# Will this change to a Trainium2 kernel pass its check?

The kernel runs 4 model parts in a row (deberta, vae, musicgen, opt350) on the 8 cores of one Trainium2 chip. It is written with Tile and Bass and kept as a source tree under src/, which a build step joins into one file. The check builds it, runs it in the instruction-level simulator with the race detector on, and compares the outputs with a reference. The source before the change passes.

## The change

~~~diff
--- a/src/schedule.py
+++ b/src/schedule.py
@@ -63,10 +63,11 @@
         embed.keys_of_memory(k, m)
         k.stream.hold(e.norms[1].got[:])
         opt350.load(k, o, "q", "k", "v", "o")
-    def fourth():
-        k.stream.hold(e.got_v[:])
+    def third():
+        opt_attention.turn_keys(k, o)
+        k.stream.hold(e.got_x[:])
         opt350.load(k, o, "up")
-    return first, second, lambda: opt_attention.turn_keys(k, o), fourth
+    return first, second, third
 def last_stores(k, m, e, only):
     vae_attention.store_output(k, e, only)
     musicgen.store_output(k, m)
--- a/src/vae/attention.py
+++ b/src/vae/attention.py
@@ -3,6 +3,7 @@
 from src.vae import groupnorm
 from src.vae.config import KB, MINE, SCALE
 ALU, ACT = mybir.AluOpType, mybir.ActivationFunctionType
+ONE, TWO = (0, 1, 5, 6), (2, 3, 4, 7)
 def block(m):
     return slice(128 * m, 128 * m + 128)
 def spread_out(k, s, w, h, ready, banks):
@@ -14,93 +15,87 @@
             if a == KB - 1:
                 s.pe.up(mm)
     return [s.pe.n - KB + 1 + m for m in range(KB)]
-def keep_biased(k, s, out, banks, bias, at):
+def keep(k, s, out, banks, at, scale=None, bias=None):
     steps = []
     for m in range(KB):
-        ps, b = k.arena.bank(banks[m])[:, 0:MINE], k.vp.col(bias, m)
+        ps = k.arena.bank(banks[m])[:, 0:MINE]
+        a, b = (t[:, m:m + 1] if t is not None else None for t in (scale, bias))
         e = s.act if m % 2 == 0 else s.dve
         e.after(s.pe, at[m])
         if m % 2 == 0:
-            e.up(k.nc.scalar.activation(out[:, m, :], ps, ACT.Identity, bias=b))
+            more = {key: value for key, value in (("scale", a), ("bias", b)) if value is not None}
+            e.up(k.nc.scalar.activation(out[:, m, :], ps, ACT.Identity, **more))
+        elif a is None or b is None:
+            e.up(k.nc.vector.tensor_scalar(out[:, m, :], ps, b if a is None else a, None, ALU.add if a is None else ALU.mult))
         else:
-            e.up(k.nc.vector.tensor_scalar(out[:, m, :], ps, b, None, ALU.add))
+            e.up(k.nc.vector.tensor_scalar(out[:, m, :], ps, a, b, ALU.mult, ALU.add))
         steps.append((e, e.n))
     return steps
-def keys(k, v, half):
+def turn_weights(k, v):
+    nc = k.nc
+    with k.sections.open("v_turn_weights") as s:
+        for half, (bank, e) in enumerate(((0, s.act), (1, s.dve))):
+            ps = k.arena.bank_bf(bank).rearrange("p (m c) -> p m c", m=2)
+            for m in range(2):
+                for a in range(KB):
+                    mm = nc.tensor.transpose(ps[:, m, block(a)], v.w["k"][:, a, block(2 * half + m)], k.consts.eye[:])
+            e.after(s.pe, s.pe.up(mm))
+            copy = nc.scalar.copy if half == 0 else nc.vector.tensor_copy
+            e.up(copy(v.w_kT[:, 2 * half:2 * half + 2, :], ps))
+            e.last(v.w_kT, k.arena.psum)
+        s.pe.last(v.w["k"], k.consts.eye, k.arena.psum)
+def query(k, v):
     nc, g, psum = k.nc, v.norms[2], k.arena.psum
-    with k.sections.open(f"v_keys{half}") as s:
+    with k.sections.open("v_query") as s:
+        keep_warm(k, 6, 4)
+        done = groupnorm.combine(k, s, v, 2, k.vp.span("g_at", KB), k.vp.span("b_at", KB))
+        keep_warm(k, 6, 8)
         ready = []
-        if half == 0:
-            keep_warm(k, 6, 4)
-            done = groupnorm.combine(k, s, v, 2, k.vp.span("g_at", KB), k.vp.span("b_at", KB))
-            keep_warm(k, 6, 8)
-            for b in range(KB):
-                a, c = g.a[:, b:b + 1], g.b[:, b:b + 1]
-                e = s.act if b % 2 == 0 else s.dve
-                e.after(s.dve, done)
-                if b % 2 == 0:
-                    e.up(nc.scalar.activation(v.h3[:, b, :], v.x1[:, b, :], ACT.Identity, bias=c, scale=a))
-                else:
-                    e.up(nc.vector.tensor_scalar(v.h3[:, b, :], v.x1[:, b, :], a, c, ALU.mult, ALU.add))
-                ready.append((e, e.n))
-        for a in range(KB):
-            if ready:
-                s.pe.after(*ready[a])
-            for m in (2 * half, 2 * half + 1):
-                mm = nc.tensor.matmul(k.arena.bank(m)[:, 0:MINE], v.w["k"][:, a, block(m)], v.h3[:, a, :], start=a == 0, stop=a == KB - 1)
-                if a == KB - 1:
-                    s.pe.up(mm)
-        for i, e in enumerate((s.act, s.dve)):
-            m = 2 * half + i
-            ps, b = k.arena.bank(m)[:, 0:MINE], k.vp.col("b_k", m)
-            e.after(s.pe, s.pe.n - 1 + i)
-            if i == 0:
-                e.up(nc.scalar.activation(v.kT[half][:, i, :], ps, ACT.Identity, bias=b))
+        for b in range(KB):
+            a, c = g.a[:, b:b + 1], g.b[:, b:b + 1]
+            e = s.act if b % 2 == 0 else s.dve
+            e.after(s.dve, done)
+            if b % 2 == 0:
+                e.up(nc.scalar.activation(v.h3[:, b, :], v.x1[:, b, :], ACT.Identity, bias=c, scale=a))
             else:
-                e.up(nc.vector.tensor_scalar(v.kT[half][:, i, :], ps, b, None, ALU.add))
-        s.pe.last(v.w["k"], v.h3, psum)
-        s.act.last(v.kT[half], k.vp.cols, psum)
-        s.dve.last(v.kT[half], k.vp.cols, psum)
-        if half == 0:
-            s.pe.last(g.sums, k.consts.all32, k.consts.eye)
-            s.act.last(v.x1, v.h3, g.a, g.b)
-            groupnorm.combined(s, g, v.x1, v.h3)
-def values(k, v):
-    nc = k.nc
-    with k.sections.open("v_values") as s:
-        for a in range(KB):
-            mm = nc.tensor.matmul(k.arena.bank(4), v.h3[:, a, :], v.w["v"][:, a, :], start=a == 0, stop=a == KB - 1)
-        s.act.after(s.pe, s.pe.up(mm))
-        s.act.up(nc.scalar.copy(v.v[:, 0:256], k.arena.bank(4)[:, 0:256]))
-        s.act.up(nc.scalar.copy(v.v[:, 256:512], k.arena.bank(4)[:, 256:512]))
-        s.pe.last(v.h3, v.w["v"], k.arena.psum)
-        s.act.last(v.v, k.arena.psum)
-def queries(k, v):
-    with k.sections.open("v_queries") as s:
-        at = spread_out(k, s, v.w["q"], v.h3, None, range(KB))
-        keep_biased(k, s, v.q, range(KB), "b_q", at)
-        s.pe.up(keep_warm(k, 7, 3))
-        s.pe.last(v.h3, v.w["q"], k.consts.eye, k.arena.psum)
-        for e in (s.act, s.dve):
-            e.last(v.q, k.vp.cols, k.arena.psum)
+                e.up(nc.vector.tensor_scalar(v.h3[:, b, :], v.x1[:, b, :], a, c, ALU.mult, ALU.add))
+            ready.append((e, e.n))
+        at = spread_out(k, s, v.w["q"], v.h3, ready, range(KB))
+        ready = keep(k, s, v.q, range(KB), at, bias=k.vp.span("b_q", KB))
+        at = spread_out(k, s, v.w_kT, v.q, ready, (4, 5, 6, 7))
+        keep(k, s, v.qk, (4, 5, 6, 7), at, scale=g.a)
+        s.pe.last(v.w["q"], v.w_kT, v.h3, v.q, g.sums, k.consts.all32, k.consts.eye, psum)
+        s.act.last(v.x1, v.h3, v.q, v.qk, g.b, k.vp.cols, psum)
+        groupnorm.combined(s, g, v.x1, v.h3, v.q, v.qk, k.vp.cols, psum)
+        s.act.last(g.a)
+def turn_x(k, s, v, first, banks):
+    nc, steps = k.nc, []
+    for i, (bank, e) in enumerate(zip(banks, (s.act, s.dve))):
+        ps = k.arena.bank_bf(bank).rearrange("p (r c) -> p r c", r=2)
+        for r in range(2):
+            for c in range(KB):
+                mm = nc.tensor.transpose(ps[:, r, block(c)], v.got_x[:, first + 2 * i + r, c, :], k.consts.eye[:])
+        e.after(s.pe, s.pe.up(mm))
+        copy = nc.scalar.copy if i == 0 else nc.vector.tensor_copy
+        steps.append((e, e.up(copy(v.xr[:, first + 2 * i:first + 2 * i + 2, :], ps))))
+    return steps
 def attend(k, v):
     nc, bank, psum = k.nc, k.arena.bank, k.arena.psum
     with k.sections.open("v_attend") as s:
         pe, act, dve = s.pe, s.act, s.dve
         top, neg, total, inv = (v.top[:, j:j + 1] for j in range(4))
-        for n, c in ((0, 0), (0, 1), (1, 0), (1, 1)):
-            out = bank(5 + n).rearrange("p (r t) -> p r t", t=MINE)
-            nc.tensor.matmul(out, v.q[:, c, :], v.got_k[0][:, 4 * n:4 * n + 4, c, :], start=c == 0, stop=False)
+        turned = turn_x(k, s, v, 0, (0, 1))
         for n, t in ((0, top), (1, inv)):
             out = bank(5 + n).rearrange("p (r t) -> p r t", t=MINE)
-            for c in (2, 3):
-                mm = nc.tensor.matmul(out, v.q[:, c, :], v.got_k[1][:, 4 * n:4 * n + 4, c - 2, :], start=False, stop=c == 3)
+            for c in range(KB):
+                mm = nc.tensor.matmul(out, v.qk[:, c, :], v.got_x[:, 4 * n:4 * n + 4, c, :], start=c == 0, stop=c == KB - 1)
             dve.after(pe, pe.up(mm))
             dve.up(nc.vector.tensor_reduce(t, bank(5 + n), mybir.AxisListType.X, ALU.max))
-        keep_warm(k, 0, 9)
         dve.after(dve)
         act.after(dve, dve.up(nc.vector.tensor_scalar(neg, top, inv, -SCALE, ALU.max, ALU.mult)))
-        dve.after(act, act.up(nc.scalar.activation(v.p[:], bank(5, 2), ACT.Exp, bias=neg, scale=SCALE, accum_out=total)))
+        exp = act.up(nc.scalar.activation(v.p[:], bank(5, 2), ACT.Exp, bias=neg, scale=SCALE, accum_out=total))
+        turned += turn_x(k, s, v, 4, (2, 3))
+        dve.after(act, exp)
         dve.up(nc.vector.reciprocal(inv, total))
         dve.after(dve)
         for half, b in ((0, 4), (1, 7)):
@@ -110,36 +105,42 @@
             for r in range(4):
                 mm = nc.tensor.transpose(ps[:, r, :], cols[:, block(r)], k.consts.eye[:])
             pe.up(mm)
+        at = pe.n
         for half, b, e in ((0, 4, dve), (1, 7, act)):
-            e.after(pe, pe.n - 1 + half)
+            e.after(pe, at - 1 + half)
             ps = k.arena.bank_bf(b)[:, 0:512].rearrange("p (a t) -> p a t", t=MINE)
             copy = nc.vector.tensor_copy if half == 0 else nc.scalar.copy
             e.up(copy(v.pT[:, 4 * half:4 * half + 4, :], ps))
+        pe.after(*turned[1])
         for r in range(8):
+            pe.after(*turned[r // 2])
             if r % 4 == 0:
                 pe.after(dve if r == 0 else act)
             for m in range(KB):
-                mm = nc.tensor.matmul(bank(m)[:, 0:MINE], v.got_v[:, r, block(m)], v.pT[:, r, :], start=r == 0, stop=r == 7)
+                mm = nc.tensor.matmul(bank(ONE[m])[:, 0:MINE], v.xr[:, r, block(m)], v.pT[:, r, :], start=r == 0, stop=r == 7)
                 if r == 7:
                     pe.up(mm)
-        ready = keep_biased(k, s, v.mix, range(KB), "b_v", [pe.n - KB + 1 + m for m in range(KB)])
-        at = spread_out(k, s, v.w["o"], v.mix, ready, range(4, 8))
+        g, last_four = v.norms[2], [pe.n - KB + 1 + m for m in range(KB)]
+        ready = keep(k, s, v.h3, ONE, last_four, scale=g.a, bias=g.b)
+        at = spread_out(k, s, v.w["v"], v.h3, ready, TWO)
+        ready = keep(k, s, v.mix, TWO, at, bias=k.vp.span("b_v", KB))
+        at = spread_out(k, s, v.w["o"], v.mix, ready, ONE)
         for m in range(KB):
             dve.after(pe, at[m])
-            out = nc.vector.scalar_tensor_tensor(v.y1T[:, m, :], bank(4 + m)[:, 0:MINE], k.vp.col("b_o", m), v.x1[:, m, :], ALU.add, ALU.add)
+            out = nc.vector.scalar_tensor_tensor(v.y1T[:, m, :], bank(ONE[m])[:, 0:MINE], k.vp.col("b_o", m), v.x1[:, m, :], ALU.add, ALU.add)
             pe.after(dve, dve.up(out))
-            mm = nc.tensor.transpose(k.arena.bank_bf(0)[:, block(m)], v.y1T[:, m, :], k.consts.eye[:])
+            mm = nc.tensor.transpose(k.arena.bank_bf(2)[:, block(m)], v.y1T[:, m, :], k.consts.eye[:])
         whole = pe.up(mm)
         for m in range(KB):
-            mm = nc.tensor.transpose(k.arena.bank_bf(1)[0:64, block(m)], v.y1T[:, m, 1:MINE:2], k.consts.eye[:])
+            mm = nc.tensor.transpose(k.arena.bank_bf(3)[0:64, block(m)], v.y1T[:, m, 1:MINE:2], k.consts.eye[:])
         act.after(pe, pe.up(mm))
-        act.up(nc.scalar.copy(v.odd[:], k.arena.bank_bf(1)[0:64, 0:512]))
+        act.up(nc.scalar.copy(v.odd[:], k.arena.bank_bf(3)[0:64, 0:512]))
         act.last(v.odd)
         act.after(pe, whole)
-        act.up(nc.scalar.copy(v.y1[:], k.arena.bank_bf(0)[:, 0:512]))
-        pe.last(v.q, *v.got_k, v.got_v, v.p, v.pT, v.mix, v.w["o"], v.y1T, k.consts.eye, psum)
-        act.last(v.p, v.top, v.pT, v.mix, v.y1, k.vp.cols, psum)
-        dve.last(v.p, v.top, v.pT, v.mix, v.x1, v.y1T, k.vp.cols, psum)
+        act.up(nc.scalar.copy(v.y1[:], k.arena.bank_bf(2)[:, 0:512]))
+        pe.last(v.qk, v.got_x, v.xr, v.p, v.pT, v.h3, v.mix, v.w["v"], v.w["o"], v.y1T, k.consts.eye, psum)
+        act.last(v.p, v.top, v.pT, v.xr, v.h3, v.mix, v.y1, g.a, g.b, k.vp.cols, psum)
+        dve.last(v.p, v.top, v.pT, v.xr, v.h3, v.mix, v.x1, v.y1T, g.a, g.b, k.vp.cols, psum)
 def home(v):
     return v.home[:], lambda rank: v.home[:, rank, :], v.y1[:]
 def store_output(k, v, only):
--- a/src/vae/conv.py
+++ b/src/vae/conv.py
@@ -81,8 +81,11 @@
         s.dve.after(s.pe)
         s.act.after(s.dve, s.dve.up(k.nc.vector.scalar_tensor_tensor(
             pair(v.x1[:, m, :]), pair(ps), k.vp.col("b_c2c", m), x[:, m], ALU.add, ALU.add, accum_out=g.pay[:, m:m + 1])))
+        s.pool.after(s.dve)
         s.act.up(k.nc.scalar.activation(v.junk[:, 0, m, :], v.x1[:, m, :], ACT.Square, accum_out=g.pay[:, KB + m:KB + m + 1]))
+        s.pool.up(k.nc.gpsimd.tensor_copy(v.x1b[:, m, :], v.x1[:, m, :]))
     def finish(s):
+        s.pool.last(v.x1, v.x1b)
         s.act.last(v.y, v.x1, v.junk, g.pay)
         s.dve.last(y0T, v.x1, g.pay)
     convolve(k, v, 1, runs(v.y[:]), keep, finish)
--- a/src/vae/layer.py
+++ b/src/vae/layer.py
@@ -11,7 +11,7 @@
             k.stream.rows(v.w[n], k.ins["vae_w_" + n][:, :])
 def run(k, v, y0T, beside):
     got = [g.got for g in v.norms]
-    with Exchange(k, [got[0][:], got[1][:], got[2][:], v.got_k[0][:], v.got_k[1][:], v.got_v[:], v.rows[:]], 7) as x:
+    with Exchange(k, [got[0][:], got[1][:], got[2][:], v.got_x[:], v.rows[:]], 5) as x:
         conv.prepare(k, v)
         conv.first_stats(k, v, y0T)
         x.gather(0, got[0][:], v.norms[0].pay[:])
@@ -22,15 +22,10 @@
         beside[1]()
         conv.second(k, v, y0T)
         x.gather(2, got[2][:, :, 0:STATS], v.norms[2].pay[:, 0:STATS])
+        x.gather(3, v.got_x[:].rearrange("p r b t -> p r (b t)"), v.x1b[:].rearrange("p b t -> p (b t)"))
+        attention.turn_weights(k, v)
         beside[2]()
-        for half in range(2):
-            attention.keys(k, v, half)
-            mine, all_ = v.kT[half][:].rearrange("p b t -> p (b t)"), v.got_k[half][:].rearrange("p r b t -> p r (b t)")
-            x.gather(3 + 3 * half, all_, mine, hold=half == 1)
-        attention.values(k, v)
-        x.gather(4, v.got_v[:], v.v[:])
-        beside[3]()
-        attention.queries(k, v)
+        attention.query(k, v)
         attention.attend(k, v)
-        x.hand_over(5, v.rows[:], v.odd[:])
+        x.hand_over(4, v.rows[:], v.odd[:])
 
--- a/src/vae/plan.py
+++ b/src/vae/plan.py
@@ -16,9 +16,10 @@
         self.w_c = [at(f"v_w_c{i}", [128, 3, KB, DIM], BF, o + 12_288 * i) for i in range(2)]
         o += 24_576
         self.w = {n: at(f"v_w_{n}", [128, KB, DIM], BF, o + 4_096 * i) for i, n in enumerate("qkvo")}
+        self.w_kT = at("v_w_kT", [128, KB, DIM], BF, VAE_WEIGHTS)
         o = VAE_WORK
-        self.got_k = [at(f"v_got_k{i}", [128, 8, 2, MINE], BF, o + 4_096 * i) for i in range(2)]
-        self.got_v = at("v_got_v", [128, 8, DIM], BF, o + 8_192)
+        self.got_x = at("v_got_x", [128, 8, KB, MINE], BF, o)
+        self.xr = at("v_xr", [128, 8, DIM], BF, o + 8_192)
         o += 16_384
         self.norms = [Norm(at, n, o + 1_088 * n) for n in range(3)]
         o += 3_264
@@ -35,8 +36,8 @@
         self.q = at("v_q", [128, KB, MINE], BF, o)
         self.h3 = at("v_h3", [128, KB, MINE], BF, o + 1_024)
         o += 2_208
-        self.kT = [at(f"v_kT{i}", [128, 2, MINE], BF, o + 512 * i) for i in range(2)]
-        self.v = at("v_v", [128, DIM], BF, o + 1_024)
+        self.x1b = at("v_x1b", [128, KB, MINE], BF, o)
+        self.qk = at("v_qk", [128, KB, MINE], BF, o + 1_024)
         self.junk = at("v_junk", [128, 2, KB, MINE], BF, o + 2_048)
         self.p = at("v_p", [128, 8 * MINE], BF, o + 2_048)
         self.pT = at("v_pT", [128, 8, MINE], BF, o + 4_096)
~~~

## Review

The diff replaces the key and value gathers of the VAE attention by one gather of x1b, adds v.w_kT at VAE_WEIGHTS, puts xr on the bytes of got_v, and moves work between sections. Question: which tiles lie at VAE_WEIGHTS and around x1b, qk, junk and p in src/vae/plan.py?

~~~text
$ cat -n src/vae/plan.py | sed -n '1,60p'
1	from src.common.arena import BF, F32
2	from src.common.map import EDGES, HOME_1, VAE_WEIGHTS, VAE_WORK
3	from src.vae.config import DIM, KB, MINE, PAY, RUN
4	class Norm:
5	    def __init__(self, at, n, o):
6	        self.pay = at(f"v_pay{n}", [128, PAY], F32, o)
7	        self.got = at(f"v_got{n}", [128, 8, PAY], F32, o + 128)
8	        self.sums = at(f"v_sums{n}", [128, 2 * KB], F32, o + 896)
9	        self.mean = at(f"v_mean{n}", [128, 2, KB], F32, o + 928)
10	        self.t = at(f"v_t{n}", [128, 3, KB], F32, o + 960)
11	        self.a = at(f"v_a{n}", [128, KB], F32, o + 1_024)
12	        self.b = at(f"v_b{n}", [128, KB], F32, o + 1_056)
13	class Plan:
14	    def __init__(self, arena):
15	        at, o = arena.place, VAE_WEIGHTS
16	        self.w_c = [at(f"v_w_c{i}", [128, 3, KB, DIM], BF, o + 12_288 * i) for i in range(2)]
17	        o += 24_576
18	        self.w = {n: at(f"v_w_{n}", [128, KB, DIM], BF, o + 4_096 * i) for i, n in enumerate("qkvo")}
19	        o = VAE_WORK
20	        self.got_k = [at(f"v_got_k{i}", [128, 8, 2, MINE], BF, o + 4_096 * i) for i in range(2)]
21	        self.got_v = at("v_got_v", [128, 8, DIM], BF, o + 8_192)
22	        o += 16_384
23	        self.norms = [Norm(at, n, o + 1_088 * n) for n in range(3)]
24	        o += 3_264
25	        self.h = at("v_h", [128, KB, 2, RUN + 2], BF, o)
26	        self.y = at("v_y", [128, KB, MINE], F32, o + 1_056)
27	        self.x1 = at("v_x1", [128, KB, MINE], F32, o + 3_104)
28	        o += 5_152
29	        self.edge = at("v_edge", [128, 4, 32], F32, EDGES)
30	        self.picked = at("v_picked", [128, KB, 4, 32], F32, o)
31	        self.ends = at("v_ends", [128, KB, 4], F32, o + 2_048)
32	        self.valid = at("v_valid", [128, 4], F32, o + 2_112)
33	        self.b_time = at("v_b_time", [128, KB], F32, o + 2_144)
34	        self.top = at("v_top", [128, 4], F32, o + 2_176)
35	        self.q = at("v_q", [128, KB, MINE], BF, o)
36	        self.h3 = at("v_h3", [128, KB, MINE], BF, o + 1_024)
37	        o += 2_208
38	        self.kT = [at(f"v_kT{i}", [128, 2, MINE], BF, o + 512 * i) for i in range(2)]
39	        self.v = at("v_v", [128, DIM], BF, o + 1_024)
40	        self.junk = at("v_junk", [128, 2, KB, MINE], BF, o + 2_048)
41	        self.p = at("v_p", [128, 8 * MINE], BF, o + 2_048)
42	        self.pT = at("v_pT", [128, 8, MINE], BF, o + 4_096)
43	        self.mix = at("v_mix", [128, KB, MINE], BF, o + 6_144)
44	        self.y1T = at("v_y1T", [128, KB, MINE], BF, o + 7_168)
45	        self.y1 = at("v_y1", [128, DIM], BF, o + 2_048)
46	        self.odd = at("v_odd", [64, DIM], BF, o + 3_072)
47	        self.rows = at("v_rows", [128, DIM], BF, o + 8_192)
48	        self.home = at("v_home", [MINE, 8, DIM], BF, HOME_1)
~~~

src/vae/plan.py lines 15 to 18 show v.w_c[0] at VAE_WEIGHTS, where v.w_kT would lie. Question for src/vae/conv.py: which section does convolve open, how do keep and finish run in it, and does its section have a pool engine for the new x1b copy?

~~~text
$ cat -n src/vae/conv.py | sed -n '1,80p'
1	from concourse import mybir
2	from src.common import tables
3	from src.common.warm import keep_warm
4	from src.vae import edges, groupnorm
5	from src.vae.config import KB, MINE, RUN
6	ALU, ACT = mybir.AluOpType, mybir.ActivationFunctionType
7	def runs(t):
8	    return t.rearrange("p b (u t) -> p b u t", u=2)
9	def tokens(y0T):
10	    return y0T[:, 0:KB, :].rearrange("p b (h t) -> p b h t", h=2)[:, :, :, 16:80]
11	def first_stats(k, v, y0T):
12	    nc, x, g = k.nc, tokens(y0T), v.norms[0]
13	    junk = v.junk[:].rearrange("p i b (u t) -> p i b u t", u=2)
14	    with k.sections.open("v_stats") as s:
15	        for b in range(KB):
16	            s.act.up(nc.scalar.activation(junk[:, 0, b], x[:, b], ACT.Identity, accum_out=g.pay[:, b:b + 1]))
17	            s.dve.up(nc.vector.tensor_tensor_reduce(junk[:, 1, b], x[:, b], x[:, b], 1.0, 0.0, ALU.mult, ALU.add, g.pay[:, KB + b:KB + b + 1]))
18	        edges.put(k, s, g, x)
19	        for e in (s.act, s.dve):
20	            e.last(y0T, g.pay, v.junk)
21	        s.pool.last(y0T, g.pay)
22	def prepare(k, v):
23	    nc = k.nc
24	    nc.vector.tensor_tensor(v.b_time[:], k.vp.span("b_c1c", KB), k.vp.span("time", KB), ALU.add)
25	    nc.vector.tensor_reduce(v.valid[:], v.edge[:], mybir.AxisListType.X, ALU.add)
26	def convolve(k, v, n, src, keep, finish):
27	    nc, g = k.nc, v.norms[n]
28	    gain, bias = (k.vp.span(name + "_r" + str(n + 1), KB) for name in ("g", "b"))
29	    with k.sections.open(f"v_conv{n}") as s:
30	        pe, act, dve = s.pe, s.act, s.dve
31	        keep_warm(k, 6, 10 if n == 0 else 5)
32	        edges.mask(k, s.pool, v, g, (0, 1), nc.gpsimd)
33	        done = groupnorm.combine(k, s, v, n, gain, bias)
34	        edges.pick(k, s, v, g)
35	        act.after(dve, done)
36	        own = []
37	        for b in range(KB):
38	            out = v.h[:, b, :, 1:RUN + 1]
39	            own.append(act.up(nc.scalar.activation(out, src[:, b], ACT.Silu, bias=g.b[:, b:b + 1], scale=g.a[:, b:b + 1])))
40	            if b == 1:
41	                ends = edges.activate(k, s, v, g)
42	        def step(m, j, a, start, stop):
43	            ps = k.arena.bank(m)[:, 0:MINE]
44	            return nc.tensor.matmul(ps, v.w_c[n][:, j, a, 128 * m:128 * m + 128], v.h[:, a, :, j:j + RUN], start=start, stop=stop)
45	        if n == 1:
46	            tables.load(k, tables.LN_EXP)
47	        keep_warm(k, 6, 8)
48	        for a in range(KB):
49	            pe.after(act, own[a])
50	            for m in range(KB):
51	                step(m, 1, a, a == 0, False)
52	        pe.after(dve, ends)
53	        for m in range(KB):
54	            for a in range(KB):
55	                for j in (0, 2):
56	                    mm = step(m, j, a, False, a == KB - 1 and j == 2)
57	            pe.up(mm)
58	            keep(s, m, k.arena.bank(m)[:, 0:MINE])
59	        s.pe.last(v.w_c[n], v.h, g.sums, k.consts.all32, k.consts.eye, k.arena.psum)
60	        s.pool.last(g.got, v.edge, v.picked)
61	        s.act.last(v.h, v.ends, g.a, g.b)
62	        groupnorm.combined(s, g, v.edge, v.picked, v.ends, v.valid, v.h, k.vp.cols, k.arena.psum)
63	        finish(s)
64	def first(k, v, y0T):
65	    g = v.norms[1]
66	    def keep(s, m, ps):
67	        s.act.after(s.pe)
68	        s.dve.after(s.act, s.act.up(k.nc.scalar.activation(v.y[:, m, :], ps, ACT.Identity, bias=v.b_time[:, m:m + 1], accum_out=g.pay[:, m:m + 1])))
69	        s.dve.up(k.nc.vector.tensor_tensor_reduce(v.junk[:, 1, m, :], v.y[:, m, :], v.y[:, m, :], 1.0, 0.0, ALU.mult, ALU.add, g.pay[:, KB + m:KB + m + 1]))
70	    def finish(s):
71	        s.pool.after(s.act)
72	        edges.put(k, s, g, runs(v.y[:]))
73	        s.pool.last(v.y, g.pay)
74	        s.act.last(y0T, v.y, v.b_time, g.pay, k.arena.psum)
75	        s.dve.last(v.y, v.junk, g.pay)
76	    convolve(k, v, 0, tokens(y0T), keep, finish)
77	def second(k, v, y0T):
78	    g, x = v.norms[2], tokens(y0T)
79	    def keep(s, m, ps):
80	        pair = lambda t: t.rearrange("p (u t) -> p u t", u=2)
~~~

src/vae/conv.py has s.pool in convolve. Hazards: w_kT bytes shared with other tiles, the gathers, stream holds, psum banks, and the x1b write order. The diff turns four beside steps into three in src/schedule.py, and a stream hold now names got_x. Question: in src/schedule.py, what runs in the steps beside the VAE layer, and in which order are loads issued?

~~~text
$ cat -n src/schedule.py | sed -n '1,80p'
1	from contextlib import ExitStack
2	from src.common import tables
3	from src.common.arena import Arena
4	from src.common.consts import Consts
5	from src.common.map import PARAMS
6	from src.common.params import Params
7	from src.common.section import Sections
8	from src.common.stream import Stream
9	from src.common.warm import keep_warm
10	from src.deberta import ffn
11	from src.deberta import layer as deberta
12	from src.deberta import load as deberta_load
13	from src.deberta.config import VECTORS as DEBERTA_VECTORS
14	from src.deberta.plan import Plan as DebertaPlan
15	from src.musicgen import embed, mlp
16	from src.musicgen import layer as musicgen
17	from src.musicgen.config import VECTORS as MUSICGEN_VECTORS
18	from src.musicgen.plan import Plan as MusicgenPlan
19	from src.opt350 import attention as opt_attention
20	from src.opt350 import layer as opt350
21	from src.opt350.config import VECTORS as OPT_VECTORS
22	from src.opt350.plan import Plan as OptPlan
23	from src.vae import attention as vae_attention
24	from src.vae import edges
25	from src.vae import layer as vae
26	from src.vae.config import VECTORS as VAE_VECTORS
27	from src.vae.plan import Plan as VaePlan
28	class Kernel:
29	    def __init__(self, tc, ins, outs, stack):
30	        self.tc, self.nc, self.ins, self.outs = tc, tc.nc, ins, outs
31	        self.arena = Arena(tc, stack)
32	        self.consts = Consts(self.nc, self.arena, 0)
33	        self.sections = Sections(tc, self.nc)
34	        self.stream = Stream(tc, self.nc.sync, "stream", 12)
35	        self.start = Stream(tc, self.nc.scalar, "start", 2)
36	        self.side = Stream(tc, self.nc.gpsimd, "side", 4)
37	    def read_index(self):
38	        self.parity_v = self.nc.vector.partition_id() % 2
39	        self.rank_g = self.nc.gpsimd.partition_id()
40	        self.parity_g = self.rank_g % 2
41	def params(k, layer, prefix, names, slot):
42	    vectors = [(n, k.ins[prefix + n] if n != "time" else k.ins[prefix + n][0, :]) for n in names]
43	    return Params(k, layer, vectors, PARAMS + 512 * slot, k.side)
44	def after_norm(k, m, e):
45	    musicgen.load(k, m, "mem", "co", "up")
46	    edges.load(k, e)
47	    k.consts.load_rest(k.side)
48	    k.vp = params(k, "v", "vae_", VAE_VECTORS, 1)
49	    k.mp = params(k, "m", "musicgen_", MUSICGEN_VECTORS, 2)
50	    k.op = params(k, "o", "opt350_", OPT_VECTORS, 3)
51	def between(k, m, o):
52	    musicgen.load(k, m, "down")
53	    opt350.load(k, o, "k_past")
54	    k.consts.cast()
55	    for p in (k.vp, k.mp, k.op):
56	        p.turn(7)
57	def beside_vae(k, d, e, m, o):
58	    def first():
59	        ffn.turn_back(k, d)
60	        k.stream.hold(e.norms[0].got[:])
61	        opt350.load(k, o, "v_past")
62	    def second():
63	        embed.keys_of_memory(k, m)
64	        k.stream.hold(e.norms[1].got[:])
65	        opt350.load(k, o, "q", "k", "v", "o")
66	    def fourth():
67	        k.stream.hold(e.got_v[:])
68	        opt350.load(k, o, "up")
69	    return first, second, lambda: opt_attention.turn_keys(k, o), fourth
70	def last_stores(k, m, e, only):
71	    vae_attention.store_output(k, e, only)
72	    musicgen.store_output(k, m)
73	def run(tc, ins, outs):
74	    with ExitStack() as stack:
75	        stack.enter_context(tc.manual_schedule())
76	        k = Kernel(tc, ins, outs, stack)
77	        nc = k.nc
78	        d, e, m, o = DebertaPlan(k.arena), VaePlan(k.arena), MusicgenPlan(k.arena), OptPlan(k.arena)
79	        k.read_index()
80	        k.consts.load_eye(k.start)
~~~

No result so far shows the calls in src/vae/layer.py or its Exchange. Question: how does src/vae/layer.py order its gathers, its sections and the beside steps, and which weights does it load through the stream?

~~~text
$ cat -n src/vae/layer.py | sed -n '1,40p'
1	from src.common import tables
2	from src.common.exchange import Exchange
3	from src.vae import attention, conv, edges
4	from src.vae.config import STATS
5	def load(k, v, *names):
6	    for n in names:
7	        if n in ("c1", "c2"):
8	            w = v.w_c[n == "c2"]
9	            k.stream.load(w, (w[:], k.ins["vae_w_" + n][:, :, :].rearrange("j (a p) c -> p j a c", p=128)))
10	        else:
11	            k.stream.rows(v.w[n], k.ins["vae_w_" + n][:, :])
12	def run(k, v, y0T, beside):
13	    got = [g.got for g in v.norms]
14	    with Exchange(k, [got[0][:], got[1][:], got[2][:], v.got_k[0][:], v.got_k[1][:], v.got_v[:], v.rows[:]], 7) as x:
15	        conv.prepare(k, v)
16	        conv.first_stats(k, v, y0T)
17	        x.gather(0, got[0][:], v.norms[0].pay[:])
18	        tables.load(k, tables.SILU)
19	        beside[0]()
20	        conv.first(k, v, y0T)
21	        x.gather(1, got[1][:], v.norms[1].pay[:])
22	        beside[1]()
23	        conv.second(k, v, y0T)
24	        x.gather(2, got[2][:, :, 0:STATS], v.norms[2].pay[:, 0:STATS])
25	        beside[2]()
26	        for half in range(2):
27	            attention.keys(k, v, half)
28	            mine, all_ = v.kT[half][:].rearrange("p b t -> p (b t)"), v.got_k[half][:].rearrange("p r b t -> p r (b t)")
29	            x.gather(3 + 3 * half, all_, mine, hold=half == 1)
30	        attention.values(k, v)
31	        x.gather(4, v.got_v[:], v.v[:])
32	        beside[3]()
33	        attention.queries(k, v)
34	        attention.attend(k, v)
35	        x.hand_over(5, v.rows[:], v.odd[:])
~~~

src/schedule.py lines 58 to 68 issue loads of v_past, then q, k, v and o, then up beside the VAE layer. Question: does src/common/map.py put any other region on the VAE_WEIGHTS bytes, where w_kT would lie?

~~~text
$ cat -n src/common/map.py | sed -n '1,60p'
1	PARAMS = 5_376
2	EDGES = 7_424
3	VAE_WEIGHTS = 7_936
4	MUSICGEN_WORK = VAE_WEIGHTS
5	OPT_WORK = 33_408
6	DEBERTA_UP = VAE_WEIGHTS + 40_960
7	OPT_WEIGHTS = DEBERTA_UP
8	MUSICGEN_DOWN = OPT_WEIGHTS + 16_384
9	DEBERTA_DOWN = DEBERTA_UP + 36_864
10	VAE_WORK = DEBERTA_DOWN
11	DEBERTA_TOKENS = DEBERTA_DOWN + 36_864
12	OPT_DOWN = DEBERTA_TOKENS
13	OPT_TURNED = DEBERTA_TOKENS + 8_192
14	HOME_1 = DEBERTA_TOKENS + 18_432
15	DEBERTA_HEADS = DEBERTA_TOKENS + 30_720
16	MUSICGEN_WEIGHTS = DEBERTA_HEADS
~~~

src/vae/layer.py imports Exchange from src/common/exchange.py and passes 7 as its third argument, which the change makes 5. Question: how do the figure, the gather numbers 3, 4 and 6, the hand_over number 5 and hold reach the semaphores and waits?

~~~text
$ cat -n src/common/exchange.py | sed -n '1,80p'
1	from concourse import bass, mybir
2	from concourse.libnrt import PhysicalAddress, get_dma_mask_from_physical, logical_to_physical_core_id
3	GROUPS = [list(range(8))]
4	NODES = 256
5	BY_SENDER = "R p c -> S p R c"
6	class Exchange:
7	    def __init__(self, k, outs, sems):
8	        self.k = k
9	        self.collective = k.tc.collective(replica_groups=GROUPS, shared_outs=outs, sems=sems)
10	    def __enter__(self):
11	        self.cc = self.collective.__enter__()
12	        return self
13	    def __exit__(self, *error):
14	        return self.collective.__exit__(*error)
15	    def send(self, i, out, in_, **pattern):
16	        return self.cc.remote_dma_broadcast_einops(out, in_, remote_sem=self.cc.sems[i], **pattern)
17	    def wait(self, i, inc, out, hold=False):
18	        self.cc.wait_inc(self.cc.sems[i], inc, acquire=[out], block_collective=hold)
19	    def gather(self, i, out, in_, pattern=BY_SENDER, hold=False):
20	        self.wait(i, self.send(i, out, in_, repeat=pattern), out, hold)
21	    def scatter(self, i, out, in_, pattern, **sizes):
22	        self.wait(i, self.send(i, out, in_, rearrange=pattern, sizes=sizes or None), out)
23	    def arms(self):
24	        return self.k.tc.SwitchCoreId([mybir.EngineType.Pool], n=NODES)
25	    def hand_over(self, i, out, in_):
26	        for arm in self.arms():
27	            rank = arm.logical % 8
28	            if rank < 2:
29	                there = out[64 * rank:64 * rank + 64]
30	                self.cc.remote_dma_fused([transfer(there, in_, self.cc.sems[i], **to) for to in every_core(arm)])
31	        self.cc.wait_inc(self.cc.sems[i], 2 * 2, acquire=[out])
32	    def collect(self, i, homes):
33	        for arm in self.arms():
34	            rank = arm.logical % 8
35	            for j, (_, slot, source) in enumerate(homes):
36	                self.cc.remote_dma(slot(rank), source, remote_sem=self.cc.sems[i + j], **address(arm, 0, 16))
37	            if rank == 0:
38	                for j, (buffer, _, _) in enumerate(homes):
39	                    self.cc.wait_inc(self.cc.sems[i + j], 4 * 16 + 4 * 8, acquire=[buffer])
40	def address(arm, rank, engines, taken=0):
41	    to = logical_to_physical_core_id(arm.logical - arm.logical % 8 + rank, arm.node_id_4, trn_type="TRN2")
42	    pa = PhysicalAddress.from_phys(to, node_id=arm.node_id_4)
43	    free = get_dma_mask_from_physical(arm.pa.phys, to) & ~taken
44	    mine = [e for e in range(16) if free >> e & 1][:engines]
45	    return dict(pid=pa.pnc, routing_id=pa.rid, dma_engine_mask=sum(1 << e for e in mine))
46	def transfer(out, in_, sem, pid, routing_id, dma_engine_mask):
47	    to = bass.Dst(out, rid=routing_id, pnc=pid, write_sem=sem.sem)
48	    return bass.RemoteDMATransfer(dma_engine_mask=dma_engine_mask, srcs=[in_], dsts=[to], alu_op=bass.HOSTGEN_ALU_COPY)
49	def every_core(arm):
50	    taken, keywords = 0, {}
51	    for rank in (4, 5, 6, 7, 0, 1, 2, 3):
52	        keywords[rank] = address(arm, rank, 2, taken)
53	        taken |= keywords[rank]["dma_engine_mask"]
54	    assert taken == 0xFFFF
55	    return [keywords[rank] for rank in range(8)]
~~~

No line of src/common/section.py, which src/schedule.py line 7 imports, was printed. Question: how do sections share semaphores, and what does last record?

~~~text
$ cat -n src/common/section.py | sed -n '1,60p'
1	ENGINES = ("tensor", "scalar", "vector", "gpsimd", "sync")
2	class Steps:
3	    def __init__(self, engine, sem, done):
4	        self.engine, self.sem, self.done, self.n = engine, sem, done, 0
5	    def up(self, inst, by=1):
6	        inst.then_inc(self.sem, by)
7	        self.n += by
8	        return self.n
9	    def after(self, other, n=None):
10	        if n != 0:
11	            self.engine.wait_ge(other.sem, other.n if n is None else n)
12	    def last(self, *tensors):
13	        assert self.n, "nothing counted yet"
14	        self.done.setdefault((self.sem, self.n), []).extend(t if hasattr(t, "space") and hasattr(t, "ap") and not hasattr(t, "alloc_name") else t[:] for t in tensors)
15	class Sections:
16	    def __init__(self, tc, nc, sets=2):
17	        self.tc, self.nc, self.turn = tc, nc, 0
18	        self.sets = [{e: tc.alloc_semaphore(f"step_{e}_{i}") for e in ENGINES[:4]} for i in range(sets)]
19	        self.dma = {}
20	    def open(self, name, dma=()):
21	        sems = self.sets[self.turn % len(self.sets)]
22	        self.turn += 1
23	        for d in dma:
24	            if d not in self.dma:
25	                self.dma[d] = self.tc.alloc_semaphore(f"dma_{d}")
26	        return Section(self, name, sems, {d: self.dma[d] for d in dma})
27	class Section:
28	    def __init__(self, owner, name, sems, dma):
29	        self.done = {}
30	        self.guard = owner.tc.tile_critical(name=name, done=self.done)
31	        nc = owner.nc
32	        self.pe, self.act, self.dve, self.pool = (Steps(getattr(nc, e), sems[e], self.done) for e in ENGINES[:4])
33	        self.dma = {d: Steps(nc.sync, sem, self.done) for d, sem in dma.items()}
34	    def __enter__(self):
35	        self.guard.__enter__()
36	        return self
37	    def __exit__(self, *error):
38	        return self.guard.__exit__(*error)
~~~

The diff shows the attention only in hunks, and untouched lines between them decide the banks and the waits. Question: what does spread_out in src/vae/attention.py do in its unchanged lines?

~~~text
$ cat -n src/vae/attention.py | sed -n '1,60p'
1	from concourse import mybir
2	from src.common.warm import keep_warm
3	from src.vae import groupnorm
4	from src.vae.config import KB, MINE, SCALE
5	ALU, ACT = mybir.AluOpType, mybir.ActivationFunctionType
6	def block(m):
7	    return slice(128 * m, 128 * m + 128)
8	def spread_out(k, s, w, h, ready, banks):
9	    for a in range(KB):
10	        if ready:
11	            s.pe.after(*ready[a])
12	        for m in range(KB):
13	            mm = k.nc.tensor.matmul(k.arena.bank(banks[m])[:, 0:MINE], w[:, a, block(m)], h[:, a, :], start=a == 0, stop=a == KB - 1)
14	            if a == KB - 1:
15	                s.pe.up(mm)
16	    return [s.pe.n - KB + 1 + m for m in range(KB)]
17	def keep_biased(k, s, out, banks, bias, at):
18	    steps = []
19	    for m in range(KB):
20	        ps, b = k.arena.bank(banks[m])[:, 0:MINE], k.vp.col(bias, m)
21	        e = s.act if m % 2 == 0 else s.dve
22	        e.after(s.pe, at[m])
23	        if m % 2 == 0:
24	            e.up(k.nc.scalar.activation(out[:, m, :], ps, ACT.Identity, bias=b))
25	        else:
26	            e.up(k.nc.vector.tensor_scalar(out[:, m, :], ps, b, None, ALU.add))
27	        steps.append((e, e.n))
28	    return steps
29	def keys(k, v, half):
30	    nc, g, psum = k.nc, v.norms[2], k.arena.psum
31	    with k.sections.open(f"v_keys{half}") as s:
32	        ready = []
33	        if half == 0:
34	            keep_warm(k, 6, 4)
35	            done = groupnorm.combine(k, s, v, 2, k.vp.span("g_at", KB), k.vp.span("b_at", KB))
36	            keep_warm(k, 6, 8)
37	            for b in range(KB):
38	                a, c = g.a[:, b:b + 1], g.b[:, b:b + 1]
39	                e = s.act if b % 2 == 0 else s.dve
40	                e.after(s.dve, done)
41	                if b % 2 == 0:
42	                    e.up(nc.scalar.activation(v.h3[:, b, :], v.x1[:, b, :], ACT.Identity, bias=c, scale=a))
43	                else:
44	                    e.up(nc.vector.tensor_scalar(v.h3[:, b, :], v.x1[:, b, :], a, c, ALU.mult, ALU.add))
45	                ready.append((e, e.n))
46	        for a in range(KB):
47	            if ready:
48	                s.pe.after(*ready[a])
49	            for m in (2 * half, 2 * half + 1):
50	                mm = nc.tensor.matmul(k.arena.bank(m)[:, 0:MINE], v.w["k"][:, a, block(m)], v.h3[:, a, :], start=a == 0, stop=a == KB - 1)
51	                if a == KB - 1:
52	                    s.pe.up(mm)
53	        for i, e in enumerate((s.act, s.dve)):
54	            m = 2 * half + i
55	            ps, b = k.arena.bank(m)[:, 0:MINE], k.vp.col("b_k", m)
56	            e.after(s.pe, s.pe.n - 1 + i)
57	            if i == 0:
58	                e.up(nc.scalar.activation(v.kT[half][:, i, :], ps, ACT.Identity, bias=b))
59	            else:
60	                e.up(nc.vector.tensor_scalar(v.kT[half][:, i, :], ps, b, None, ALU.add))
~~~

The lines of src/vae/attention.py past 60 hold attend. Question: which lines of attend stay in place after the change?

~~~text
$ cat -n src/vae/attention.py | sed -n '61,140p'
61	        s.pe.last(v.w["k"], v.h3, psum)
62	        s.act.last(v.kT[half], k.vp.cols, psum)
63	        s.dve.last(v.kT[half], k.vp.cols, psum)
64	        if half == 0:
65	            s.pe.last(g.sums, k.consts.all32, k.consts.eye)
66	            s.act.last(v.x1, v.h3, g.a, g.b)
67	            groupnorm.combined(s, g, v.x1, v.h3)
68	def values(k, v):
69	    nc = k.nc
70	    with k.sections.open("v_values") as s:
71	        for a in range(KB):
72	            mm = nc.tensor.matmul(k.arena.bank(4), v.h3[:, a, :], v.w["v"][:, a, :], start=a == 0, stop=a == KB - 1)
73	        s.act.after(s.pe, s.pe.up(mm))
74	        s.act.up(nc.scalar.copy(v.v[:, 0:256], k.arena.bank(4)[:, 0:256]))
75	        s.act.up(nc.scalar.copy(v.v[:, 256:512], k.arena.bank(4)[:, 256:512]))
76	        s.pe.last(v.h3, v.w["v"], k.arena.psum)
77	        s.act.last(v.v, k.arena.psum)
78	def queries(k, v):
79	    with k.sections.open("v_queries") as s:
80	        at = spread_out(k, s, v.w["q"], v.h3, None, range(KB))
81	        keep_biased(k, s, v.q, range(KB), "b_q", at)
82	        s.pe.up(keep_warm(k, 7, 3))
83	        s.pe.last(v.h3, v.w["q"], k.consts.eye, k.arena.psum)
84	        for e in (s.act, s.dve):
85	            e.last(v.q, k.vp.cols, k.arena.psum)
86	def attend(k, v):
87	    nc, bank, psum = k.nc, k.arena.bank, k.arena.psum
88	    with k.sections.open("v_attend") as s:
89	        pe, act, dve = s.pe, s.act, s.dve
90	        top, neg, total, inv = (v.top[:, j:j + 1] for j in range(4))
91	        for n, c in ((0, 0), (0, 1), (1, 0), (1, 1)):
92	            out = bank(5 + n).rearrange("p (r t) -> p r t", t=MINE)
93	            nc.tensor.matmul(out, v.q[:, c, :], v.got_k[0][:, 4 * n:4 * n + 4, c, :], start=c == 0, stop=False)
94	        for n, t in ((0, top), (1, inv)):
95	            out = bank(5 + n).rearrange("p (r t) -> p r t", t=MINE)
96	            for c in (2, 3):
97	                mm = nc.tensor.matmul(out, v.q[:, c, :], v.got_k[1][:, 4 * n:4 * n + 4, c - 2, :], start=False, stop=c == 3)
98	            dve.after(pe, pe.up(mm))
99	            dve.up(nc.vector.tensor_reduce(t, bank(5 + n), mybir.AxisListType.X, ALU.max))
100	        keep_warm(k, 0, 9)
101	        dve.after(dve)
102	        act.after(dve, dve.up(nc.vector.tensor_scalar(neg, top, inv, -SCALE, ALU.max, ALU.mult)))
103	        dve.after(act, act.up(nc.scalar.activation(v.p[:], bank(5, 2), ACT.Exp, bias=neg, scale=SCALE, accum_out=total)))
104	        dve.up(nc.vector.reciprocal(inv, total))
105	        dve.after(dve)
106	        for half, b in ((0, 4), (1, 7)):
107	            cols = v.p[:, 512 * half:512 * half + 512]
108	            pe.after(dve, dve.up(nc.vector.tensor_scalar(cols, cols, inv, None, ALU.mult)))
109	            ps = k.arena.bank_bf(b)[:, 0:512].rearrange("p (a t) -> p a t", t=MINE)
110	            for r in range(4):
111	                mm = nc.tensor.transpose(ps[:, r, :], cols[:, block(r)], k.consts.eye[:])
112	            pe.up(mm)
113	        for half, b, e in ((0, 4, dve), (1, 7, act)):
114	            e.after(pe, pe.n - 1 + half)
115	            ps = k.arena.bank_bf(b)[:, 0:512].rearrange("p (a t) -> p a t", t=MINE)
116	            copy = nc.vector.tensor_copy if half == 0 else nc.scalar.copy
117	            e.up(copy(v.pT[:, 4 * half:4 * half + 4, :], ps))
118	        for r in range(8):
119	            if r % 4 == 0:
120	                pe.after(dve if r == 0 else act)
121	            for m in range(KB):
122	                mm = nc.tensor.matmul(bank(m)[:, 0:MINE], v.got_v[:, r, block(m)], v.pT[:, r, :], start=r == 0, stop=r == 7)
123	                if r == 7:
124	                    pe.up(mm)
125	        ready = keep_biased(k, s, v.mix, range(KB), "b_v", [pe.n - KB + 1 + m for m in range(KB)])
126	        at = spread_out(k, s, v.w["o"], v.mix, ready, range(4, 8))
127	        for m in range(KB):
128	            dve.after(pe, at[m])
129	            out = nc.vector.scalar_tensor_tensor(v.y1T[:, m, :], bank(4 + m)[:, 0:MINE], k.vp.col("b_o", m), v.x1[:, m, :], ALU.add, ALU.add)
130	            pe.after(dve, dve.up(out))
131	            mm = nc.tensor.transpose(k.arena.bank_bf(0)[:, block(m)], v.y1T[:, m, :], k.consts.eye[:])
132	        whole = pe.up(mm)
133	        for m in range(KB):
134	            mm = nc.tensor.transpose(k.arena.bank_bf(1)[0:64, block(m)], v.y1T[:, m, 1:MINE:2], k.consts.eye[:])
135	        act.after(pe, pe.up(mm))
136	        act.up(nc.scalar.copy(v.odd[:], k.arena.bank_bf(1)[0:64, 0:512]))
137	        act.last(v.odd)
138	        act.after(pe, whole)
139	        act.up(nc.scalar.copy(v.y1[:], k.arena.bank_bf(0)[:, 0:512]))
140	        pe.last(v.q, *v.got_k, v.got_v, v.p, v.pT, v.mix, v.w["o"], v.y1T, k.consts.eye, psum)
~~~

src/common/map.py gives VAE_WEIGHTS 7936, equal to MUSICGEN_WORK, so w_kT spans 7936 to 12032 on w_c[0] bytes and possibly on MusicGen tiles. Question: which MusicGen tiles lie on 7936 to 12032?

~~~text
$ cat -n src/musicgen/plan.py | sed -n '1,60p'
1	from src.common.arena import BF, F32
2	from src.common.map import MUSICGEN_DOWN, MUSICGEN_WEIGHTS, MUSICGEN_WORK
3	from src.musicgen.config import DIM, HB, HID, KB, MB, MEM, T, TAIL
4	class Plan:
5	    def __init__(self, arena):
6	        at, o = arena.place, MUSICGEN_WEIGHTS
7	        self.w = {n: at(f"m_w_{n}", [128, KB, 128], BF, o + 2_048 * i) for i, n in enumerate(("q", "k", "v", "cq"))}
8	        o += 8_192
9	        self.w |= {n: at(f"m_w_{n}", [128, MB, 128], BF, o + 1_536 * i) for i, n in enumerate(("ck", "cv"))}
10	        o += 3_072
11	        self.w |= {n: at(f"m_w_{n}", [128, KB, DIM], BF, o + 16_384 * i) for i, n in enumerate(("o", "co"))}
12	        o += 32_768
13	        self.w["up"] = at("m_w_up", [128, KB, HID], BF, o)
14	        self.mem = at("m_mem", [128, MEM], BF, o + 8_192)
15	        self.memT = at("m_memT", [128, MB, T], BF, o + 9_728)
16	        self.ckT = at("m_ckT", [128, T], BF, o + 11_264)
17	        self.cv = at("m_cv", [128, 128], BF, o + 11_520)
18	        self.w["down"] = at("m_w_down", [128, HB, DIM], BF, MUSICGEN_DOWN)
19	        o = MUSICGEN_WORK
20	        self.x = at("m_x", [T, DIM], F32, o)
21	        self.xn = at("m_xn", [T, DIM], BF, o + 4_096)
22	        self.hT = at("m_hT", [128, KB, T], BF, o + 6_144)
23	        o += 8_192
24	        self.qT = at("m_qT", [128, T], BF, o)
25	        self.kT = at("m_kT", [128, T], BF, o + 256)
26	        self.v = at("m_v", [128, 128], BF, o + 512)
27	        self.s = at("m_s", [T, 2, T], F32, o + 768)
28	        self.p = at("m_p", [T, 2, T], BF, o + 1_792)
29	        self.pT = at("m_pT", [T, 2, T], BF, o + 2_304)
30	        self.mix = [at(f"m_mix{i}", [128, T], BF, o + 2_816 + 256 * i) for i in range(2)]
31	        self.got = [at(f"m_got{i}", [128, 8, T], BF, o + 3_328 + 2_048 * i) for i in range(2)]
32	        self.small = at("m_small", [128, 24], F32, o + 7_424)
33	        self.soft = at("m_soft", [128, 4, 2], F32, o + 7_520)
34	        o += 7_552
35	        self.hid = at("m_hid", [128, HB, T], BF, o)
36	        self.part = at("m_part", [T, DIM], BF, o + 1_024)
37	        self.tail = at("m_tail", [128, KB, TAIL], BF, o + 3_072)
38	        self.got_tail = at("m_got_tail", [128, 8, KB * TAIL], BF, o + 3_456)
39	        self.xT_tail = at("m_xT_tail", [128, KB, TAIL], F32, o + 6_528)
40	        o += 7_296
41	        self.got_rows = at("m_got_rows", [128, DIM], BF, o)
42	        self.y2_mine = at("m_y2_mine", [16, DIM], BF, MUSICGEN_WORK + 6_144)
43	        self.y2 = at("m_y2", [128, DIM], BF, MUSICGEN_WORK + 4_096)
~~~

src/schedule.py was printed to line 80 and the run goes on past it. Question: in which order does run issue the VAE, MusicGen and OPT layers, and which loads and stores sit between them?

~~~text
$ cat -n src/schedule.py | sed -n '80,130p'
80	        k.consts.load_eye(k.start)
81	        deberta_load.first(k, d)
82	        keep_warm(k, 4, 8, k.consts.ones)
83	        tables.load(k, tables.LN_EXP)
84	        nc.gpsimd.keepalive_nop([nc.gpsimd.lower_ap(d.x[6][:])])
85	        deberta_load.second(k, d)
86	        k.stream.hold(d.win[2][:])
87	        deberta_load.third(k, d)
88	        k.dp = params(k, "d", "deberta_", DEBERTA_VECTORS, 0)
89	        vae.load(k, e, "c1")
90	        deberta.project_and_mix(k, d)
91	        k.stream.hold(d.gotB[64:128])
92	        vae.load(k, e, "c2", *"kvqo")
93	        musicgen.load(k, m, "ck", "cv", "q", "k", "v", "o", "cq")
94	        k.dp.turn(7)
95	        deberta.feed_forward(k, d, lambda: after_norm(k, m, e), lambda: between(k, m, o))
96	        vae.run(k, e, d.y0T, beside_vae(k, d, e, m, o))
97	        k.stream.hold(e.rows[:])
98	        opt350.load(k, o, "down")
99	        opt_attention.clear(k, o)
100	        only = dict(cond=nc.sync.partition_id() == 0)
101	        musicgen.run(k, m, e.rows, o.xT, [vae_attention.home(e), deberta.home(d)])
102	        k.stream.hold(m.got_rows[:])
103	        deberta.store_output(k, d, only)
104	        ride = m.y2[:], m.y2_mine[:], "R p c -> S (R p) c"
105	        opt350.run(k, o, lambda: mlp.fold_rows(k, m), ride, lambda: last_stores(k, m, e, only))
~~~

src/schedule.py lines 96 to 105 start MusicGen after the VAE, so the MusicGen tiles on w_kT come later. Earlier results left pool work inside the convolve section unseen, and also where waits on the pool count stand. Question: in src/vae/edges.py, which instructions of mask, pick and put run on pool ahead of the x1b copies, and what do their waits count?

~~~text
$ cat -n src/vae/edges.py | sed -n '1,60p'
1	import concourse.bass as bass
2	import numpy as np
3	from concourse import mybir
4	from src.vae.config import KB, MINE, RUN, STATS
5	ALU, ACT = mybir.AluOpType, mybir.ActivationFunctionType
6	def table():
7	    start = lambda s, run: 256 * (s // 2) + 64 * (s % 2) + 128 * run
8	    ends = {start(s, run) + 63 * last: 4 * s + 2 * run + last for s in range(8) for run in range(2) for last in range(2)}
9	    t = np.zeros((8, 4, 32), np.float32)
10	    for s in range(8):
11	        for run in range(2):
12	            for behind in range(2):
13	                token = start(s, run) + (64 if behind else -1)
14	                if token in ends:
15	                    t[s, 2 * run + behind, ends[token]] = 1
16	    return np.broadcast_to(t.reshape(8, 1, 128), (8, 128, 128)).copy().reshape(8 * 128, 128)
17	def load(k, v):
18	    data = k.nc.inline_tensor(table(), name="edge_table")
19	    k.side.load(v.edge, (v.edge[:].rearrange("p a b -> p (a b)"), data[bass.ds(k.rank_g * 128, 128), :]))
20	def put(k, s, g, src):
21	    out = g.pay[:, STATS:].rearrange("p (b u j) -> p b u j", u=2, j=2)
22	    s.pool.up(k.nc.gpsimd.tensor_copy(out, src[:, :, :, 0:RUN:RUN - 1]))
23	def mask(k, e, v, g, sides, engine):
24	    words = g.got[:, :, STATS:].rearrange("p r (b j) -> p b r j", j=4)
25	    for side in sides:
26	        mask = v.edge[:, side, :].rearrange("p (r j) -> p r j", j=4).unsqueeze(1).to_broadcast([128, KB, 8, 4])
27	        out = v.picked[:, :, side, :].rearrange("p b (r j) -> p b r j", j=4)
28	        e.up(engine.tensor_tensor(out, words, mask, ALU.mult))
29	def pick(k, s, v, g):
30	    mask(k, s.dve, v, g, (2, 3), k.nc.vector)
31	    s.dve.after(s.pool)
32	    s.dve.after(s.dve)
33	    return s.dve.up(k.nc.vector.tensor_reduce(v.ends[:], v.picked[:], mybir.AxisListType.X, ALU.add))
34	def activate(k, s, v, g):
35	    nc, dve = k.nc, s.dve
36	    wide = lambda t: t[:].unsqueeze(2).to_broadcast([128, KB, 4])
37	    dve.after(dve)
38	    dve.up(nc.vector.tensor_tensor(v.ends[:], v.ends[:], wide(g.a), ALU.mult))
39	    dve.after(dve)
40	    s.act.after(dve, dve.up(nc.vector.tensor_tensor(v.ends[:], v.ends[:], wide(g.b), ALU.add)))
41	    dve.after(s.act, s.act.up(nc.scalar.activation(v.ends[:], v.ends[:], ACT.Silu)))
42	    valid = v.valid[:].rearrange("p (u j) -> p u j", j=2).unsqueeze(1).to_broadcast([128, KB, 2, 2])
43	    out = v.h[:, :, :, 0:RUN + 2:RUN + 1]
44	    return dve.up(nc.vector.tensor_tensor(out, v.ends[:].rearrange("p b (u j) -> p b u j", j=2), valid, ALU.mult))
~~~

src/vae/edges.py line 31 is the wait on pool in the convolution path; the copies that the change adds come after it in the trace of convolve. Precision stays open. The other hazards named, shared bytes of w_kT, xr and x1b, PSUM bank turns, the pool count, and the order of the hold on got_x, were followed to lines that were read. Question: does the changed kernel pass the check?

## Verdict

1. The change gathers x1b instead of keys and values, folds the key weights into qk, and applies the value weights after the mix. The dropped q·b_k and q·W_k·b terms are constant over a softmax row.
2. Bytes: w_kT (7936 to 12032) covers the first 4096 bytes of w_c[0], released by conv.py line 59, and m_x, whose layer starts after the VAE (schedule.py lines 96 and 101). got_x and xr fill the 16384 bytes of got_k and got_v; x1b and qk fill those of kT and v.
3. Pool: the x1b copies wait on the DVE count. pick (edges.py line 31) precedes them, and finish lists the final pool count.
4. Banks: banks 0 to 3 are refilled only behind turned[0] to turned[3]. Banks 5 and 6 are free after exp, which precedes the pT waits. Banks 4 and 7 follow the pT copies. spread_out starts all four output banks after the wait for ready[0]; TWO and ONE share no bank. at keeps the pT counts, and DVE waits on exp by number.
5. Gathers: five slots serve indices 0 to 4, once each. Without hold, the wait still names got_x in acquire (exchange.py line 18). The stream hold follows gather 3.
6. Sections list their final counts.
7. The greatest risk is bf16 rounding of x1b, qk and the mix. No tolerance was read, so it stays open, but likely holds.

Forecast: passes.

## The check

~~~text
tile_stack_deberta_vae_musicgen_opt350.py: 41 modules, 1908 lines
Relative error of output 0 in the simulator: 2.821e-03
Relative error of output 1 in the simulator: 3.838e-03
Relative error of output 2 in the simulator: 4.667e-03
Relative error of output 3 in the simulator: 9.305e-03
1 passed
~~~

## What the pass rests on

The changed kernel passed with errors from 2.821e-03 to 9.305e-03, which settles the precision question for these inputs. ONE and TWO separate the banks that ACT and DVE still read from those that PE refills. Question: does lib/concourse show a PSUM bank conflict as a kind of RaceCondition?

~~~text
$ grep -rnE 'RaceCondition|race.*(PSUM|psum)|(PSUM|psum).*race' lib/concourse
(library or docs, not printed)
~~~

A change of banks acts where both tuples are used. Question: which lines of src/vae now use ONE and TWO, so that an edit of a single bank reaches each of them?

~~~text
$ grep -rnE 'ONE|TWO' src/vae
src/vae/attention.py:6:ONE, TWO = (0, 1, 5, 6), (2, 3, 4, 7)
src/vae/attention.py:120:                mm = nc.tensor.matmul(bank(ONE[m])[:, 0:MINE], v.xr[:, r, block(m)], v.pT[:, r, :], start=r == 0, stop=r == 7)
src/vae/attention.py:124:        ready = keep(k, s, v.h3, ONE, last_four, scale=g.a, bias=g.b)
src/vae/attention.py:125:        at = spread_out(k, s, v.w["v"], v.h3, ready, TWO)
src/vae/attention.py:126:        ready = keep(k, s, v.mix, TWO, at, bias=k.vp.span("b_v", KB))
src/vae/attention.py:127:        at = spread_out(k, s, v.w["o"], v.mix, ready, ONE)
src/vae/attention.py:130:            out = nc.vector.scalar_tensor_tensor(v.y1T[:, m, :], bank(ONE[m])[:, 0:MINE], k.vp.col("b_o", m), v.x1[:, m, :], ALU.add, ALU.add)
~~~

The grep pointed to race_detector.pyi lines 41 to 44, where a PSUM bank conflict is a kind of RaceCondition, and src/vae/attention.py lines 120 to 130 are the users of ONE and TWO. This patch moves one bank of TWO from 4 to 5, which ONE holds too. Question: does the detector report bank 5?

The disjoint bank tuples ONE and TWO guard the mix that keep reads out of PSUM. At line 125 PE starts filling every bank of TWO after ready[0] alone, while ACT, after column block 0, still has to read bank 5 for block 2 into h3. With 5 in TWO in place of 4, no wait orders that ACT read before the PE matmul that starts bank 5, so the accesses should race in v_attend; the mix at lines 126 and 127 repeats the pattern.

~~~diff
--- a/src/vae/attention.py
+++ b/src/vae/attention.py
@@ -3,7 +3,7 @@
 from src.vae import groupnorm
 from src.vae.config import KB, MINE, SCALE
 ALU, ACT = mybir.AluOpType, mybir.ActivationFunctionType
-ONE, TWO = (0, 1, 5, 6), (2, 3, 4, 7)
+ONE, TWO = (0, 1, 5, 6), (2, 3, 5, 7)
 def block(m):
     return slice(128 * m, 128 * m + 128)
 def spread_out(k, s, w, h, ready, banks):
~~~

The build should complete, and the race detector should stop the run with a RaceCondition or its PSUM bank kind, between a PE matmul write and an ACT activation read of bank 5 in spread_out and keep.

~~~text
tile_stack_deberta_vae_musicgen_opt350.py: 41 modules, 1908 lines
E   concourse.bass_interp.WorkerRaceCondition: Worker process crashed during simulation: 1 (exit code 1), 2 (exit code 1), 3 (exit code 1), 4 (exit code 1), 5 (exit code 1), 6 (exit code 1), 7 (exit code 1), 8 (exit code 1)
E   Worker 1 raised bass_rust.PsumBankConflict: PSUM bank conflict (core 0): Activation READ(psum) and the earlier PE WRITE(psum) both use PSUM bank 5, partitions 0-31, and nothing orders them: the earlier instruction is PE instruction #1283 and engine Activation is only synchronized with PE instructions through #1279. Two engines may not access one 2048-byte PSUM bank within the same 32-partition quadrant at the same time, reads included and whether or not their bytes overlap (here partitions 0-127 on PE and 0-127 on Activation): the bank is one single-ported RAM per partition and the hardware does not arbitrate. On trn2 the NEFF runs to completion and NRT reports TRAINIUM_NC_ERROR_TYPE_PSUM_COLLISION (NRT_EXEC_COMPLETED_WITH_ERR, code 1004), a colliding read can return corrupted data and a colliding Activation or DVE write is mostly dropped; measured for every pairing of a PE write, an Activation read or write and a DVE read or write in one block, clean across quadrants and across banks. Order the two with a semaphore wait, or put them on different banks. (neuron-cc's scheduler fen
E   Prior Instruction I-2918 :  PE Matmult out=[dt.float32@psum_set+2560:[[4096, 128], [1, 128]]] in=[dt.bfloat16@timed_kernel/v_h3_201_set:[[512, 128], [1, 128]], dt.bfloat16@timed_kernel/v_w_v_165_set+256:[[2048, 128], [1, 128]]] start_tensor_calc=True stop_tensor_calc=False tile_size=(128, 128) tile_position=(0, 0)  layer=timed_kernel
E   Current Instruction I-2912 : ACT Activation wait:S[step_tensor_0]>=84 out=[dt.bfloat16@timed_kernel/v_h3_201_set+256:[[512, 128], [1, 128]]] in=[dt.float32@psum_set+2560:[[4096, 128], [1, 128]], dt.float32@timed_kernel/v_b2_190_set+2:[[4, 128], [1, 1]], dt.float32@timed_kernel/v_a2_189_set+2:[[4, 128], [1, 1]], 0] func=ActivationFunctionType.Identity  update:S[step_scalar_0]++1 layer=timed_kernel
E   Prior WRITE AP: PhysicalAccessPattern(ap=[[4096, 128], [1, 128]], offset=2560, dtype=dt.float32, dynamic_ap_info=None, memref='psum', memsetref='psum_set', shape_register=None, bass_ap=None)
E   Current READ AP: PhysicalAccessPattern(ap=[[4096, 128], [1, 128]], offset=2560, dtype=dt.float32, dynamic_ap_info=None, memref='psum', memsetref='psum_set', shape_register=None, bass_ap=None)
E   Prior Instruction Traceback:
E     File "test_sim_stack_deberta_vae_musicgen_opt350.py", line 1161, in test_tile_stack_deberta_vae_musicgen_opt350
E       _rtest()
E     File "test_sim_stack_deberta_vae_musicgen_opt350.py", line 867, in test_tile_stack_deberta_vae_musicgen_opt350
E       _ret = tile_stack_deberta_vae_musicgen_opt350_kernel(tc, ins, outs)
E     File "src/main.py:8, in tile_stack_deberta_vae_musicgen_opt350_kernel
E       schedule__run(tc, ins, outs)
E     File "src/schedule.py:97, in schedule__run
E       vae_layer__run(k, e, d.y0T, schedule__beside_vae(k, d, e, m, o))
E     File "src/vae/layer.py:29, in vae_layer__run
E       vae_attention__attend(k, v)
E     File "src/vae/attention.py:125, in vae_attention__attend
E       at = vae_attention__spread_out(k, s, v.w["v"], v.h3, ready, vae_attention__TWO)
E     File "src/vae/attention.py:14, in vae_attention__spread_out
E       mm = k.nc.tensor.matmul(k.arena.bank(banks[m])[:, 0:vae_config__MINE], w[:, a, vae_attention__block(m)], h[:, a, :], start=a == 0, stop=a == vae_config__KB - 1)
E   Current Instruction Traceback:
E     File "test_sim_stack_deberta_vae_musicgen_opt350.py", line 1161, in test_tile_stack_deberta_vae_musicgen_opt350
E       _rtest()
E     File "test_sim_stack_deberta_vae_musicgen_opt350.py", line 867, in test_tile_stack_deberta_vae_musicgen_opt350
E       _ret = tile_stack_deberta_vae_musicgen_opt350_kernel(tc, ins, outs)
E     File "src/main.py:8, in tile_stack_deberta_vae_musicgen_opt350_kernel
E       schedule__run(tc, ins, outs)
E     File "src/schedule.py:97, in schedule__run
E       vae_layer__run(k, e, d.y0T, schedule__beside_vae(k, d, e, m, o))
E     File "src/vae/layer.py:29, in vae_layer__run
E       vae_attention__attend(k, v)
E     File "src/vae/attention.py:124, in vae_attention__attend
E       ready = vae_attention__keep(k, s, v.h3, vae_attention__ONE, last_four, scale=g.a, bias=g.b)
E     File "src/vae/attention.py:27, in vae_attention__keep
E       e.up(k.nc.scalar.activation(out[:, m, :], ps, vae_attention__ACT.Identity, **more))
E   (The other workers' errors are in this exception's `raised`, and on stderr.)
1 failed
~~~

## Why

In src/vae/attention.py, `attend` of the changed kernel writes the `v.w["v"]` product to the banks in `TWO`, (2, 3, 4, 7), while `keep` reads the banks in `ONE`, (0, 1, 5, 6), into `v.h3`. `spread_out` waits for `ready[0]` and then starts all four output banks, so that wait does not cover the later reads in `keep`. With 5 in place of 4 in `TWO`, the run ended in PsumBankConflict: nothing ordered the PE matmul of line 125 and the Activation read of line 124 on bank 5. The two runs bear out the bank choice; they do not isolate the `v.x1b` copy, the dropped `hold` or the placement of `v.w_kT`. In `attend`, a product started after `ready[0]` held where it shared no bank with the reads still pending, and failed where both used bank 5.

Read before the verdict: src/vae/plan.py:1-60, src/vae/conv.py:1-80, src/schedule.py:1-80, src/vae/layer.py:1-40, src/common/map.py:1-60, src/common/exchange.py:1-80, src/common/section.py:1-60, src/vae/attention.py:1-60, src/vae/attention.py:61-140, src/musicgen/plan.py:1-60, src/schedule.py:80-130, src/vae/edges.py:1-60.
